# Will this change to a Trainium2 kernel pass its check?

The kernel runs 3 model parts in a row (lintf, moonenc, read2) on the 8 cores of one Trainium2 chip. It is written with Tile and Bass and kept as a source tree under src/, which a build step joins into one file. The check builds it, runs it in the instruction-level simulator with the race detector on, and compares the outputs with a reference. The source before the change passes.

## The change

~~~diff
--- a/src/common/consts.py
+++ b/src/common/consts.py
@@ -17,4 +17,9 @@
         p.memset(e.sb("m_qkT")[:], 0.0).then_inc(s, 1)
         p.wait_ge(s, 2)
         p.memset(e.sb("m_h2T")[96:105, :, :], 1.0).then_inc(s, 1)
+def table(e):
+    s, p = e.sem("const"), e.pool
+    with e.tc.tile_critical(name="zeros", done={(s, 12): [e.sb(f"tabT{k}")[:] for k in range(12)]}):
+        for k in range(12):
+            p.memset(e.sb(f"tabT{k}")[64:128, 4, :], 0.0).then_inc(s, 1)
 
--- a/src/common/exchange.py
+++ b/src/common/exchange.py
@@ -1,6 +1,6 @@
 ALL = [list(range(8))]
-def meet(e, outs, sems=1, ins=()):
-    return e.tc.collective(replica_groups=ALL, shared_outs=[o[:] for o in outs], shared_ins=list(ins), sems=sems)
+def meet(e, outs, sems=1, stream=None):
+    return e.tc.collective(replica_groups=ALL, shared_outs=[o[:] for o in outs], sems=sems, stream=stream)
 def gather(cc, out, src, pattern, slot=0):
     n = cc.remote_dma_broadcast_einops(out, src, remote_sem=cc.sems[slot], repeat=pattern)
     cc.wait_inc(cc.sems[slot], n, acquire=[out])
--- a/src/common/pipe.py
+++ b/src/common/pipe.py
@@ -5,10 +5,6 @@
         if k == 0 and begun is not None:
             last.then_inc(begun, 1)
     return last
-def keep_warm(pe, out, ident, rhs, n):
-    for _ in range(n):
-        last = pe.matmul(out, ident, rhs, start=True, stop=True)
-    return last
 def transposes(pe, blocks, ident):
     for out, src in blocks:
         n = src.shape[0]
--- a/src/common/sems.py
+++ b/src/common/sems.py
@@ -5,7 +5,6 @@
     "pe3": "in_s_ps a_sT",
     "pe4": "in_mix a_mix",
     "pe5": "in_mix_tp a_mix_tp u_ps",
-    "pe6": "in_warm a_warm s_warm g_warm",
     "dve0": "in_ln o_hn f_y a_rot b_y d_y s_m e_dg",
     "dve1": "in_hT_v o_hT0 m_y0 a_qkT1 s_acc e_out1",
     "dve5": "in_v a_mixT1",
--- /dev/null
+++ b/src/common/warm.py
@@ -0,0 +1,9 @@
+def fill(e, bank, n, last=False):
+    mask = e.sb("mask3")[:].rearrange("p b t -> p (b t)")
+    for _ in range(n):
+        product = e.pe.matmul(e.bank(bank, [128, 384]), e.sb("ident")[:], mask, start=True, stop=True)
+    if last:
+        product.then_inc(e.sem("warm"), 1)
+def claim(e, done, *banks):
+    done[(e.sem("warm"), 1)] = [e.sb("ident")[:], e.sb("mask3")[:], *(e.pairs[p][:] for p in sorted({k // 2 for k in banks}))]
+
--- a/src/lintf/front.py
+++ b/src/lintf/front.py
@@ -1,4 +1,5 @@
-from src.common import exchange, pipe
+from concourse import mybir
+from src.common import evac, exchange, warm
 from src.lintf import attend, norm_in, project, qkv
 def section(e):
     s, sb = e.sem, e.sb
@@ -21,13 +22,16 @@
         (s("in_mixn"), 9): [sb("den")[:]],
         (s("in_mix_tp"), 3): [sb("mixn")[:]],
         (s("in_mixT"), 3): [sb("mixT")[:], e.pairs[1][:]],
-        (s("in_warm"), 1): [sb("ident")[:], sb("mask3")[:], e.pairs[3][:]],
+        (s("in_spare"), 1): [sb("spare")[:]],
     }
     with e.tc.tile_critical(name="lintf_front", done=done):
         e.pool.memset(sb("vaug")[:, :, :, 64:65], 1.0).then_inc(s("in_one"), 1)
         e.pool.memset(sb("qz")[:], 0.0).then_inc(s("in_one"), 1)
         for eng in (e.pe, e.dve):
             eng.wait_ge(s("in_one"), 2)
+        warm.claim(e, done, 7)
+        warm.fill(e, 7, 20)
+        evac.table(e, mybir.ActivationFunctionType.Exp).then_inc(s("in_spare"), 1)
         norm_in.stats(e, 0)
         norm_in.stats(e, 1)
         norm_in.vectors(e, 0)
@@ -43,6 +47,7 @@
         norm_in.evacuate(e, 0)
         norm_in.flip(e, 1)
         norm_in.evacuate(e, 1)
+        warm.fill(e, 7, 5)
         qkv.project(e, 0)
         qkv.soften(e, 0)
         qkv.activate(e, 0)
@@ -63,7 +68,7 @@
         attend.turn(e, 1)
         attend.mix(e, 2)
         attend.turn(e, 2)
-        pipe.keep_warm(e.pe, e.bank(7, [128, 384]), sb("ident")[:], sb("mask3")[:].rearrange("p b t -> p (b t)"), 8).then_inc(s("in_warm"), 1)
+        warm.fill(e, 7, 17, last=True)
 def run(e):
     with exchange.meet(e, [e.sb("mix_r")]) as cc:
         section(e)
--- a/src/lintf/project.py
+++ b/src/lintf/project.py
@@ -1,5 +1,5 @@
 from concourse import mybir
-from src.common import evac, exchange, norms, pipe, stream
+from src.common import evac, exchange, norms, pipe, stream, warm
 from src.common.arena import BF
 from src.lintf import config as C
 from src.read2 import table
@@ -56,11 +56,14 @@
             e.sp.wait_ge(s("o_go"), 1)
             last = stream.feed(e, done, loads, n)
             project(e)
+            warm.fill(e, 4, 14)
             norm(e)
             carry(e, n)
             evac.table(e, ACTF.Gelu_apprx_tanh).then_inc(s("o_spare"), 1)
             table.claim(e, done, *units, banks=[4, 5, 6, 7])
             table.flips(e, *units, banks=[4, 5, 6, 7])
+            warm.claim(e, done, 0, 4)
+            warm.fill(e, 0, 16, last=True)
         for k in (0, 1):
             exchange.gather(cc, sb(f"h2T_a{k}")[:], sb("h2T")[:, k], "R p c t -> S p R c t", slot=k)
     return last
--- a/src/moonenc/handover.py
+++ b/src/moonenc/handover.py
@@ -1,5 +1,5 @@
 from concourse import mybir
-from src.common import evac, exchange
+from src.common import evac, exchange, warm
 from src.lintf import fold
 from src.moonenc import layer, norm
 from src.read2 import table
@@ -11,9 +11,11 @@
         (s("f_y"), 2): [sb("y0")[:], sb("xb")[:], e.pairs[0][:]],
         (s("f_spare"), 1): [sb("spare")[:], sb("power")[:]],
     }
-    with exchange.meet(e, [sb("m_hT_all")]) as cc:
+    with exchange.meet(e, [sb("m_hT_all")], stream="features") as cc:
         with e.tc.tile_critical(name="handover", done=done):
             fold.half(e, 0)
+            warm.claim(e, done, 6)
+            warm.fill(e, 6, 10, last=True)
             e.dve.wait_ge(s("f_y"), 1)
             norm.to_features(e, sb("y0")[:, 0:416], sb("m_hT")[:], sb("m_ga")[:, 0, :], 2, s("f_ln"), 0)
             fold.half(e, 1)
--- a/src/moonenc/layer.py
+++ b/src/moonenc/layer.py
@@ -1,12 +1,8 @@
 from concourse import mybir
-from src.common import evac, exchange, pipe, stream
+from src.common import evac, exchange, stream, warm
 from src.moonenc import attend, config as C, mlp, norm, qkv
 from src.read2 import table
 ACTF = mybir.ActivationFunctionType
-def warm(e, bank, n):
-    mask = e.sb("mask3")[:].rearrange("p b t -> p (b t)")
-    for _ in range(n):
-        pipe.keep_warm(e.pe, e.bank(bank, [128, 384]), e.sb("ident")[:], mask, 1).then_inc(e.sem("a_warm"), 1)
 def attention(e, loads, n, units):
     s, sb, tiles = e.sem, e.sb, C.TILES
     done = {
@@ -22,7 +18,6 @@
         (s("a_mix_tp"), 2): [sb("m_mixn")[:]],
         (s("a_cp"), 2): [],
         (s("a_mixT0"), 1): [sb("m_mixT")[:], e.pairs[3][:]], (s("a_mixT1"), 1): [sb("m_mixT")[:], e.pairs[3][:]],
-        (s("a_warm"), 13): [sb("ident")[:], sb("mask3")[:], e.pairs[1][:], e.pairs[2][:]],
         (s("a_spare"), 1): [sb("spare")[:], sb("power")[:]],
     }
     with exchange.meet(e, [sb("m_mix_r")]) as cc:
@@ -32,9 +27,10 @@
             for b in (0, 1):
                 qkv.project(e, b)
                 qkv.rotate(e, b)
-            warm(e, 4, 4)
+            warm.claim(e, done, 2, 4)
+            warm.fill(e, 4, 4)
             qkv.flip(e, 0)
-            warm(e, 4, 2)
+            warm.fill(e, 4, 2)
             qkv.flip(e, 1)
             attend.rowmax(e, 0)
             for j in range(tiles):
@@ -48,13 +44,13 @@
             attend.turn(e, 0)
             attend.mix(e, 5)
             attend.divide(e, 1)
-            warm(e, 2, 3)
+            warm.fill(e, 2, 3)
             attend.turn(e, 1)
-            warm(e, 2, 4)
             evac.table(e, ACTF.Gelu_apprx_tanh).then_inc(s("a_spare"), 1)
             if units[1]:
                 table.claim(e, done, *units, banks=[0, 1])
                 table.flips(e, *units, banks=[0, 1])
+            warm.fill(e, 2, 8, last=True)
         exchange.scatter(cc, sb("m_mix_r")[:], sb("m_mixT")[:], "R p (S t) -> S p R t", block=True)
     return n
 def block(e, layer, x, loads, n, mid, units, y0_all=None):
@@ -87,12 +83,16 @@
             mlp.carry(e, layer)
             mlp.up(e)
             mlp.down(e, out[:])
+            warm.claim(e, done, 0)
+            if not last:
+                warm.fill(e, 0, 10)
             if not last:
                 norm.to_features(e, sb("m_x")[:], sb("m_hT")[:], sb("m_ga")[:, layer + 1, :], 1, s("b_ln"), 8)
             evac.table(e, ACTF.Exp).then_inc(s("b_spare"), 1)
             if units[1]:
                 table.claim(e, done, *units, banks=[6, 7])
                 table.flips(e, *units, banks=[6, 7])
+            warm.fill(e, 0, 34 if last else 12, last=True)
         if last:
             exchange.gather(cc, got[:], out[:], "R p f -> S p R f")
         else:
--- a/src/read2/down.py
+++ b/src/read2/down.py
@@ -1,5 +1,5 @@
 from concourse import mybir
-from src.common import pipe
+from src.common import pipe, warm
 from src.common.arena import BF
 from src.read2 import config as C, norm
 ALU = mybir.AluOpType
@@ -31,6 +31,9 @@
     with e.tc.tile_critical(name="read_down", done=done):
         e.sp.wait_ge(s("d_t"), 2)
         project(e)
+        warm.claim(e, done, 4)
+        warm.fill(e, 4, 14)
         norm.rms(e, sb("r_y")[:], sb("r_h2")[:], sb("r_go")[:], 1, s("d_n"))
         flip(e)
+        warm.fill(e, 4, 4, last=True)
 
--- a/src/read2/gate.py
+++ b/src/read2/gate.py
@@ -1,5 +1,5 @@
 from concourse import mybir
-from src.common import pipe
+from src.common import pipe, warm
 from src.common.arena import BF
 from src.read2 import config as C, norm
 ALU, ACTF = mybir.AluOpType, mybir.ActivationFunctionType
@@ -40,14 +40,17 @@
         (s("g_n"), 4): [sb("r_x")[:], sb("r_sq")[:], sb("r_ss")[:], sb("r_gm")[:], sb("power")[:]],
         (s("g_t"), 2): [sb("r_h")[:], e.pairs[0][:]],
         (s("g_h"), 6): [sb("r_hT6")[:], sb("r_gu")[:], sb("r_a")[:], sb("r_hid")[:], sb("r_hidT")[:], e.pairs[0][:], e.pairs[1][:]],
-        (s("g_warm"), 1): [sb("ident")[:], sb("mask3")[:], e.pairs[2][:]],
+        (s("g_zero"), 1): [sb("r_hT")[:]],
     }
     with e.tc.tile_critical(name="read_gate", done=done):
+        warm.claim(e, done, 4)
+        e.pool.memset(sb("r_hT")[64:128, 4, :], 0.0).then_inc(s("g_zero"), 1)
+        e.pool.wait_ge(s("g_zero"), 1)
         intake(e)
         for eng in (e.act, e.dve):
             eng.wait_ge(s("g_in"), 2)
         norm.rms(e, sb("r_x")[:], sb("r_h")[:], sb("r_gm")[:], 0, s("g_n"))
         flip(e)
         hidden(e)
-        pipe.keep_warm(e.pe, e.bank(4, [128, 384]), sb("ident")[:], sb("mask3")[:].rearrange("p b t -> p (b t)"), 10).then_inc(s("g_warm"), 1)
+        warm.fill(e, 4, 14, last=True)
 
--- a/src/read2/readout.py
+++ b/src/read2/readout.py
@@ -1,5 +1,5 @@
 from concourse import mybir
-from src.common import pipe
+from src.common import pipe, warm
 from src.common.arena import BF
 from src.read2 import config as C
 ALU, ACTF, AX = mybir.AluOpType, mybir.ActivationFunctionType, mybir.AxisListType
@@ -11,8 +11,7 @@
         e.pe.wait_ge(e.sem("s_p"), g - 1)
     for n in (0, 1):
         ps, tabT, hT = e.bank(2 * (g % 2) + n, [128, 512]), e.sb(f"tabT{2 * g + n}"), e.sb("r_hT")
-        rows = [128, 128, 128, 128, 64]
-        last = pipe.accumulate(e.pe, ps, [(hT[:k, c, :], tabT[:k, c, :]) for c, k in enumerate(rows)])
+        last = pipe.accumulate(e.pe, ps, [(hT[:, c, :], tabT[:, c, :]) for c in range(5)])
     last.then_inc(e.sem("s_l"), 1)
 def weights(e, g):
     v, a, s, m, nm = e.dve, e.act, e.sem("s_m"), _max(e, g), e.sb("r_nm")[:, g : g + 1]
@@ -86,7 +85,6 @@
         (s("s_pT"), n): [e.pairs[2][:]],
         (s("s_o"), n): [sb("r_pT0")[:], sb("r_pT1")[:], *(sb(f"tab{k}")[:] for k in range(12))],
         (s("s_acc"), 2 * n): [sb("r_acc")[:], sb("r_al")[:], sb("r_send")[:], e.pairs[3][:]],
-        (s("s_warm"), 1): [sb("ident")[:], sb("mask3")[:], e.pairs[2][:]],
     }
     with e.tc.tile_critical(name="read_out", done=done):
         logits(e, 0)
@@ -105,5 +103,6 @@
             gather(e, g)
             add(e, g)
         e.pe.wait_ge(s("s_pT"), n)
-        pipe.keep_warm(e.pe, e.bank(4, [128, 384]), sb("ident")[:], sb("mask3")[:].rearrange("p b t -> p (b t)"), 44).then_inc(s("s_warm"), 1)
+        warm.claim(e, done, 4)
+        warm.fill(e, 4, 44, last=True)
 
--- a/src/schedule.py
+++ b/src/schedule.py
@@ -17,6 +17,7 @@
         n = stream.section(e, [*lintf.middle(ins), *moonenc.small(ins)], n, "load_middle")
         n = stream.section(e, table[:4], n, "load_table")
         front.run(e)
+        consts.table(e)
         n = project.run(e, [*lintf.late(ins), *table[4:8]], n, (0, 6))
         n = mlp.run(e, [*moonenc.up(ins, 0), *moonenc.bias(ins), *moonenc.qkv(ins, 0), *table[8:10]], n, (6, 2))
         handover.run(e, (8, 6))
~~~

## Review

The diff drops the names in_warm, a_warm, s_warm and g_warm from src/common/sems.py and uses e.sem("warm"), in_spare and g_zero instead. Which lines of src/ define or use names with warm, spare, g_zero or const, and does the semaphore table hold all that the new code asks for?

~~~text
$ grep -rnE 'warm|_spare|g_zero|"const"|r_hT\b|tabT|\bstream=|consts\.' src
src/schedule.py:12:        consts.build(e)
src/schedule.py:23:        consts.moon(e)
src/common/arena.py:60:    **rows(55296, *((f"tabT{k}", [128, 5, 512], BF) for k in range(12))),
src/common/arena.py:75:        ("r_acc", [128, 576], F32), ("r_h2", [128, 576], BF), ("r_hT", [128, 5, 128], BF),
src/common/pipe.py:8:def keep_warm(pe, out, ident, rhs, n):
src/common/consts.py:4:    ident, mask, s = e.sb("ident"), e.sb("mask3"), e.sem("const")
src/common/consts.py:14:    s, p = e.sem("const"), e.pool
src/common/sems.py:8:    "pe6": "in_warm a_warm s_warm g_warm",
src/common/sems.py:19:    "act3": "o_spare f_spare a_spare b_spare",
src/moonenc/handover.py:12:        (s("f_spare"), 1): [sb("spare")[:], sb("power")[:]],
src/moonenc/handover.py:20:            evac.table(e, mybir.ActivationFunctionType.Exp).then_inc(s("f_spare"), 1)
src/moonenc/layer.py:6:def warm(e, bank, n):
src/moonenc/layer.py:9:        pipe.keep_warm(e.pe, e.bank(bank, [128, 384]), e.sb("ident")[:], mask, 1).then_inc(e.sem("a_warm"), 1)
src/moonenc/layer.py:25:        (s("a_warm"), 13): [sb("ident")[:], sb("mask3")[:], e.pairs[1][:], e.pairs[2][:]],
src/moonenc/layer.py:26:        (s("a_spare"), 1): [sb("spare")[:], sb("power")[:]],
src/moonenc/layer.py:35:            warm(e, 4, 4)
src/moonenc/layer.py:37:            warm(e, 4, 2)
src/moonenc/layer.py:51:            warm(e, 2, 3)
src/moonenc/layer.py:53:            warm(e, 2, 4)
src/moonenc/layer.py:54:            evac.table(e, ACTF.Gelu_apprx_tanh).then_inc(s("a_spare"), 1)
src/moonenc/layer.py:74:    done[(s("b_spare"), 1)] = [sb("spare")[:], sb("power")[:]]
src/moonenc/layer.py:92:            evac.table(e, ACTF.Exp).then_inc(s("b_spare"), 1)
src/read2/down.py:21:    e.act.copy(e.sb("r_hT")[:, 0:4, :], ps[:, 0:4, :])
src/read2/down.py:22:    e.act.copy(e.sb("r_hT")[0:64, 4, :], ps[0:64, 4, :]).then_inc(e.sem("d_t"), 1)
src/read2/down.py:29:        (s("d_t"), 2): [sb("r_h2")[:], sb("r_hT")[:], sb("ident")[:], e.pairs[1][:]],
src/read2/readout.py:13:        ps, tabT, hT = e.bank(2 * (g % 2) + n, [128, 512]), e.sb(f"tabT{2 * g + n}"), e.sb("r_hT")
src/read2/readout.py:15:        last = pipe.accumulate(e.pe, ps, [(hT[:k, c, :], tabT[:k, c, :]) for c, k in enumerate(rows)])
src/read2/readout.py:81:        (s("s_l"), n): [sb("r_hT")[:], *(sb(f"tabT{k}")[:] for k in range(12))],
src/read2/readout.py:89:        (s("s_warm"), 1): [sb("ident")[:], sb("mask3")[:], e.pairs[2][:]],
src/read2/readout.py:108:        pipe.keep_warm(e.pe, e.bank(4, [128, 384]), sb("ident")[:], sb("mask3")[:].rearrange("p b t -> p (b t)"), 44).then_inc(s("s_warm"), 1)
src/read2/gate.py:43:        (s("g_warm"), 1): [sb("ident")[:], sb("mask3")[:], e.pairs[2][:]],
src/read2/gate.py:52:        pipe.keep_warm(e.pe, e.bank(4, [128, 384]), sb("ident")[:], sb("mask3")[:].rearrange("p b t -> p (b t)"), 10).then_inc(s("g_warm"), 1)
src/read2/table.py:10:        return blocks, [(e.sb(f"tabT{k}")[:, c : c + 2, :], ps)]
src/read2/table.py:13:    return blocks, [(e.sb(f"tabT{2 * g + n}")[0:64, 4, :], ps[:, n, :]) for n in (0, 1)]
src/read2/table.py:17:    kept = [*(e.pairs[p][:] for p in sorted({k // 2 for k in banks})), *(e.sb(f"tabT{k}")[:] for k in pieces)]
src/lintf/project.py:52:        (s("o_spare"), 1): [sb("spare")[:], sb("power")[:]],
src/lintf/project.py:61:            evac.table(e, ACTF.Gelu_apprx_tanh).then_inc(s("o_spare"), 1)
src/lintf/front.py:24:        (s("in_warm"), 1): [sb("ident")[:], sb("mask3")[:], e.pairs[3][:]],
src/lintf/front.py:66:        pipe.keep_warm(e.pe, e.bank(7, [128, 384]), sb("ident")[:], sb("mask3")[:].rearrange("p b t -> p (b t)"), 8).then_inc(s("in_warm"), 1)
~~~

The grep shows that warm, in_spare and g_zero stand in no table line; src/common/sems.py:8 holds the four old names and line 19 the other spares. From the hunk in src/common/sems.py: how does e.sem turn a name into a semaphore, and does a name outside the table give a fresh one?

~~~text
$ cat -n src/common/sems.py | sed -n '1,60p'
1	SHARED = {
2	    "pe0": "in_tp o_ps m_up f_ps a_qkv b_o d_ps s_l e_ps",
3	    "pe1": "in_qk_ps o_tp m_dn a_qk_tp b_up s_t",
4	    "pe2": "in_v_ps a_s b_dn s_o",
5	    "pe3": "in_s_ps a_sT",
6	    "pe4": "in_mix a_mix",
7	    "pe5": "in_mix_tp a_mix_tp u_ps",
8	    "pe6": "in_warm a_warm s_warm g_warm",
9	    "dve0": "in_ln o_hn f_y a_rot b_y d_y s_m e_dg",
10	    "dve1": "in_hT_v o_hT0 m_y0 a_qkT1 s_acc e_out1",
11	    "dve5": "in_v a_mixT1",
12	    "dve2": "in_qk a_max",
13	    "dve3": "in_mixn a_mixn",
14	    "dve4": "in_hn s_sum",
15	    "act0": "in_hT_a o_hT1 m_gelu a_qkT0 b_hid s_p e_out0",
16	    "act1": "in_elu m_y1 a_p s_al",
17	    "act2": "in_mixT a_mixT0 s_pT",
18	    "act4": "a_cp u_ev",
19	    "act3": "o_spare f_spare a_spare b_spare",
20	    "pool0": "in_vec o_xb",
21	    "pool1": "in_xb b_xb",
22	    "pool2": "in_rstd",
23	    "chain0": "o_ln f_ln b_ln g_n d_n e_c",
24	    "chain1": "g_h d_t",
25	}
26	OF = {name: shared for shared, names in SHARED.items() for name in names.split()}
~~~

From the grep's lines of src/common/arena.py: the group tabT0 to tabT11 begins at byte 55296 (line 60), and r_hT stands at line 75. Where do tabT and r_hT lie in SBUF, and which other tensors share the bytes of r_hT and of the twelve tabT pieces?

~~~text
$ cat -n src/common/arena.py | sed -n '1,80p'
1	from concourse import mybir
2	BF, F32 = mybir.dt.bfloat16, mybir.dt.float32
3	SIZE = 212480
4	def rows(at, *specs):
5	    out = {}
6	    for name, shape, dtype in specs:
7	        n = 2 if dtype is BF else 4
8	        for d in shape[1:]:
9	            n *= d
10	        out[name] = (at, shape, dtype)
11	        at += n + 31 & ~31
12	    out["end"] = (at, None, None)
13	    return out
14	LINTF_FRONT = rows(
15	    55296,
16	    *((f"x{g}", [128, 2, 1024], BF) for g in range(3)),
17	    *((f"hn{i}", [128, 1024], BF) for i in range(6)),
18	    ("hT", [128, 8, 768], BF),
19	    ("wq", [128, 8, 128], BF), ("wk", [128, 8, 128], BF), ("wv", [128, 8, 128], BF),
20	    ("qz", [128, 2, 768], BF), ("kT", [128, 768], BF), ("vaug", [128, 6, 2, 65], BF),
21	    ("elu0", [128, 2, 256], F32), ("elu1", [128, 2, 256], F32),
22	    ("mixn", [128, 6, 128], BF), ("mixT", [128, 768], BF),
23	    ("in_st", [128, 6, 2, 6], F32), ("in_mv", [128, 6, 2], F32), ("den", [128, 4], F32),
24	)
25	LINTF_SCORES = rows(LINTF_FRONT["hn0"][0], *((f"sT{g}{h}", [128, 1408], BF) for g in range(2) for h in range(2)))
26	LINTF_MID = rows(
27	    116736,
28	    ("w_o", [128, 8, 1024], BF),
29	    ("w_mup", [128, 8, 512], BF), ("w_mdown", [128, 4, 1024], BF),
30	    ("h2T_a0", [128, 8, 8, 48], BF), ("h2T_a1", [128, 8, 8, 48], BF), ("hidT", [128, 4, 768], BF),
31	    ("yT0", [128, 8, 4, 96], BF), ("yT1", [128, 8, 4, 96], BF),
32	    ("yr0", [128, 8, 4, 96], BF), ("yr1", [128, 8, 4, 96], BF),
33	    ("mix_r", [128, 8, 96], BF),
34	    ("x_own", [96, 1024], BF), ("row", [96, 1024], BF), ("xb", [96, 1024], F32), ("res", [96, 1024], F32),
35	    ("h2n", [96, 1024], BF), ("h2T", [128, 2, 8, 48], BF),
36	)
37	LINTF_OUT = rows(LINTF_MID["h2n"][0], ("y0", [96, 1024], BF))
38	MOON_W = {
39	    **rows(116736, ("mw_up", [128, 4, 1664], BF), ("m_bdown", [96, 2, 416], BF), ("mw_qkv", [104, 4, 3, 52], BF)),
40	    **rows(133120, ("mw_o", [52, 8, 416], BF)),
41	    **rows(149504, ("mw_down", [128, 13, 416], BF)),
42	}
43	MOON = rows(
44	    161792,
45	    ("m_n", [96, 416], BF), ("m_hT", [104, 4, 96], BF), ("m_hT_all", [104, 4, 768], BF),
46	    ("m_qk", [128, 6, 2, 52], BF), ("m_rot", [128, 8, 3, 2, 16], F32),
47	    ("m_qkT", [128, 2, 768], BF), ("m_vaug", [128, 6, 53], BF), ("m_negm", [128, 6], BF), ("m_inv", [128, 6], F32),
48	    ("r_gm", [128, 576], BF), ("r_go", [128, 576], BF),
49	)
50	MOON_LATE = rows(
51	    180224,
52	    *((f"m_pT{k}", [128, 768], BF) for k in range(3)),
53	    ("m_mixn", [128, 6, 52], BF), ("m_mixT", [52, 768], BF), ("m_mix_r", [52, 8, 96], BF),
54	    ("m_hid", [128, 13, 96], BF), ("m_h2T", [128, 4, 96], BF),
55	)
56	MOON_X = rows(192512, ("m_x", [96, 416], F32), ("m_xb", [96, 416], F32))
57	MOON_OUT = rows(161792 + 832 + 768, ("y1_all", [96, 8, 416], BF), ("m_y", [96, 416], BF))
58	TABLE = {
59	    **rows(0, *((f"tab{k}", [128, 4, 576], BF) for k in range(12))),
60	    **rows(55296, *((f"tabT{k}", [128, 5, 512], BF) for k in range(12))),
61	}
62	READ_W = {
63	    **rows(139776, ("r_wd1", [96, 8, 576], BF)),
64	    **rows(196096, ("r_wd0", [96, 8, 576], BF), ("r_gu", [96, 6, 2, 192], BF)),
65	}
66	READ = {
67	    **rows(
68	        170880,
69	        ("r_x", [128, 576], BF), ("r_h", [128, 576], BF), ("r_hT6", [96, 6, 128], BF), ("r_a", [128, 192], F32),
70	        ("r_hid", [128, 192], BF), ("r_hidT", [96, 2, 128], BF), ("r_ss", [128, 2], F32),
71	    ),
72	    **rows(
73	        116736,
74	        *((f"r_p{k}", [128, 1024], BF) for k in range(2)), *((f"r_pT{k}", [128, 8, 128], BF) for k in range(2)),
75	        ("r_acc", [128, 576], F32), ("r_h2", [128, 576], BF), ("r_hT", [128, 5, 128], BF),
76	    ),
77	    **rows(149504, ("r_o", [128, 8, 576], BF), ("r_send", [128, 576], BF)),
78	    **rows(
79	        180224,
80	        ("r_hidT_all", [96, 8, 2, 128], BF), *((f"r_dg{k}", [128, 128], BF) for k in range(8)), ("r_out", [128, 576], BF),
~~~

No name of the diff's new semaphores stands in src/common/sems.py, so the resolver is elsewhere. The arena puts r_hT after r_h2 in the group at 116736, the same start as mw_up, and tabT at 55296, the same start as x0 to x2. Which lines define e.sem, e.sb and e.bank?

~~~text
$ grep -rnE 'def (sem|sb|bank|table|place|take|drop|free|open|close)|OF\b|SHARED|arena\.|READ\b|TABLE\b|MOON_W|MOON_OUT|LINTF_FRONT|LINTF_MID|self\.pairs|def power|"power"|"r_sq"|clear' src
src/schedule.py:10:    y0_all = nc.dram_tensor("y0_all", [768, 1024], arena.BF)
src/schedule.py:11:    with nc.sbuf_tensor("arena", [128, arena.SIZE], mybir.dt.uint8), tc.manual_schedule():
src/common/arena.py:14:LINTF_FRONT = rows(
src/common/arena.py:25:LINTF_SCORES = rows(LINTF_FRONT["hn0"][0], *((f"sT{g}{h}", [128, 1408], BF) for g in range(2) for h in range(2)))
src/common/arena.py:26:LINTF_MID = rows(
src/common/arena.py:37:LINTF_OUT = rows(LINTF_MID["h2n"][0], ("y0", [96, 1024], BF))
src/common/arena.py:38:MOON_W = {
src/common/arena.py:57:MOON_OUT = rows(161792 + 832 + 768, ("y1_all", [96, 8, 416], BF), ("m_y", [96, 416], BF))
src/common/arena.py:58:TABLE = {
src/common/arena.py:66:READ = {
src/common/arena.py:81:        ("r_sq", [128, 576], F32), ("r_m", [128, 6], F32), ("r_nm", [128, 6], F32), ("r_al", [128, 6], F32), ("r_s", [128, 6], F32),
src/common/arena.py:87:    LINTF_MID["end"][0],
src/common/arena.py:94:    ("power", [128, 1], F32), ("spare", [128, 1], F32), ("o_st", [96, 2, 6], F32), ("o_mv", [96, 2], F32),
src/common/arena.py:97:for part in (LINTF_FRONT, LINTF_SCORES, LINTF_MID, LINTF_OUT, CONST, MOON_W, MOON, MOON_LATE, MOON_X, MOON_OUT, TABLE, READ_W, READ):
src/common/arena.py:99:assert MOON_W["end"][0] <= 160320 and MOON["end"][0] <= 180224 and MOON_LATE["end"][0] <= 192512 and LINTF_FRONT["end"][0] <= 116736 and CONST["end"][0] <= SIZE, (LINTF_FRONT["end"], CONST["end"])
src/common/evac.py:7:def table(e, func):
src/common/evac.py:8:    return e.act.activation(e.sb("spare")[:], e.sb("power")[:], func)
src/common/consts.py:5:    with e.tc.tile_critical(name="consts", done={(s, 5): [ident[:], mask[:], e.sb("power")[:]]}):
src/common/consts.py:9:        p.memset(e.sb("power")[:], -0.5).then_inc(s, 1)
src/common/env.py:8:        self.pairs = arena.psum(nc)
src/common/env.py:9:    def sb(self, name):
src/common/env.py:11:            offset, shape, dtype = arena.PLAN[name]
src/common/env.py:14:    def sem(self, name):
src/common/env.py:15:        name = sems.OF.get(name, name)
src/common/env.py:19:    def bank(self, k, shape, dtype=arena.F32):
src/common/env.py:20:        pair = self.pairs[k // 2][:] if dtype is arena.F32 else self.pairs[k // 2][:].bitcast(dtype)
src/common/sems.py:1:SHARED = {
src/common/sems.py:26:OF = {name: shared for shared, names in SHARED.items() for name in names.split()}
src/moonenc/handover.py:12:        (s("f_spare"), 1): [sb("spare")[:], sb("power")[:]],
src/moonenc/norm.py:10:    norms.rstd(e.pool, mv, C.EPS, e.sb("power")[:], sem, n + 2)
src/moonenc/layer.py:26:        (s("a_spare"), 1): [sb("spare")[:], sb("power")[:]],
src/moonenc/layer.py:74:    done[(s("b_spare"), 1)] = [sb("spare")[:], sb("power")[:]]
src/read2/down.py:28:        (s("d_n"), 4): [sb("r_y")[:], sb("r_sq")[:], sb("r_ss")[:], sb("r_go")[:], sb("power")[:]],
src/read2/norm.py:6:    e.act.activation(e.sb("r_sq")[:], x, ACTF.Square, accum_out=ss).then_inc(sem, 1)
src/read2/norm.py:10:    p.tensor_tensor(ss, ss, e.sb("power")[:], ALU.pow).then_inc(sem, 1)
src/read2/gate.py:40:        (s("g_n"), 4): [sb("r_x")[:], sb("r_sq")[:], sb("r_ss")[:], sb("r_gm")[:], sb("power")[:]],
src/read2/plan.py:3:def table(ins):
src/build.py:181:    def place(name):
src/lintf/norm_in.py:17:    norms.rstd(e.pool, e.sb("in_mv")[:, i], C.EPS, e.sb("power")[:], e.sem("in_rstd"), 2 * i)
src/lintf/project.py:24:    norms.rstd(p, mv, C.EPS, e.sb("power")[:], e.sem("o_ln"), 4)
(42 lines in all)
~~~

From the diff's hunk in src/read2/gate.py, which calls norm.rms and names r_x, r_sq, r_ss and power beside the new r_hT memset: which engines, semaphores and bytes does norm.rms use, and does its row or scratch extent touch r_hT?

~~~text
$ cat -n src/read2/norm.py | sed -n '1,40p'
1	from concourse import mybir
2	from src.read2 import config as C
3	ALU, ACTF = mybir.AluOpType, mybir.ActivationFunctionType
4	def rms(e, x, out, gain, k, sem):
5	    ss, p = e.sb("r_ss")[:, k : k + 1], e.pool
6	    e.act.activation(e.sb("r_sq")[:], x, ACTF.Square, accum_out=ss).then_inc(sem, 1)
7	    p.wait_ge(sem, 1)
8	    p.tensor_scalar(ss, ss, 1.0 / C.WIDTH, C.EPS, ALU.mult, ALU.add).then_inc(sem, 1)
9	    p.wait_ge(sem, 2)
10	    p.tensor_tensor(ss, ss, e.sb("power")[:], ALU.pow).then_inc(sem, 1)
11	    e.dve.wait_ge(sem, 3)
12	    e.dve.scalar_tensor_tensor(out, x, ss, gain, ALU.mult, ALU.mult).then_inc(sem, 1)
~~~

src/read2/norm.py:4-12 shows the chain: act writes r_sq and r_ss, pool works on r_ss, dve reads x and writes out; r_hT is not touched. The sem resolver at src/common/env.py:14-15 falls back to the bare name. From the src/read2/gate.py hunk: which banks and engines do intake, flip and hidden use around the pool memset and bank 4 fill?

~~~text
$ cat -n src/read2/gate.py | sed -n '1,56p'
1	from concourse import mybir
2	from src.common import pipe
3	from src.common.arena import BF
4	from src.read2 import config as C, norm
5	ALU, ACTF = mybir.AluOpType, mybir.ActivationFunctionType
6	def intake(e):
7	    y, x = e.sb("y1_all"), e.sb("r_x")
8	    for lo, n in ((0, 416), (416, 160)):
9	        last = e.dve.tensor_copy(x[0:96, lo : lo + n], y[:, 0, 0:n])
10	    last.then_inc(e.sem("g_in"), 1)
11	    for lo, n in ((0, 416), (416, 160)):
12	        last = e.act.copy(x[96:128, lo : lo + n], y[0:32, 1, 0:n])
13	    last.then_inc(e.sem("g_in"), 1)
14	def flip(e):
15	    ps = e.bank(0, [96, 6, 128], BF)
16	    e.pe.wait_ge(e.sem("g_n"), 4)
17	    pipe.transposes(e.pe, [(ps[:, c, :], e.sb("r_h")[:, c::6]) for c in range(C.KC6)], e.sb("ident")[:]).then_inc(e.sem("g_t"), 1)
18	    e.dve.wait_ge(e.sem("g_t"), 1)
19	    e.dve.tensor_copy(e.sb("r_hT6")[:], ps).then_inc(e.sem("g_t"), 1)
20	def hidden(e):
21	    ps, a, hid, s = e.bank(1, [128, 2, 192]), e.sb("r_a"), e.sb("r_hid"), e.sem("g_h")
22	    e.pe.wait_ge(e.sem("g_t"), 2)
23	    w = e.sb("r_gu")[:].rearrange("p c n h -> p c (n h)")
24	    pipe.accumulate(e.pe, ps.rearrange("p n h -> p (n h)"), [(e.sb("r_hT6")[:, c, :], w[:, c, :]) for c in range(C.KC6)]).then_inc(s, 1)
25	    e.act.wait_ge(s, 1)
26	    e.act.activation(a[:], ps[:, 0, :], ACTF.Tanh, scale=0.5).then_inc(s, 1)
27	    e.dve.wait_ge(s, 2)
28	    e.dve.scalar_tensor_tensor(a[:], a[:], 1.0, ps[:, 0, :], ALU.add, ALU.mult).then_inc(s, 1)
29	    e.dve.wait_ge(s, 3)
30	    e.dve.scalar_tensor_tensor(hid[:], a[:], 0.5, ps[:, 1, :], ALU.mult, ALU.mult).then_inc(s, 1)
31	    flat = e.bank(2, [96, 2, 128], BF)
32	    e.pe.wait_ge(s, 4)
33	    pipe.transposes(e.pe, [(flat[:, m, :], hid[:, 96 * m : 96 * m + 96]) for m in (0, 1)], e.sb("ident")[:]).then_inc(s, 1)
34	    e.act.wait_ge(s, 5)
35	    e.act.copy(e.sb("r_hidT")[:], flat).then_inc(s, 1)
36	def section(e):
37	    s, sb = e.sem, e.sb
38	    done = {
39	        (s("g_in"), 2): [sb("y1_all")[:]],
40	        (s("g_n"), 4): [sb("r_x")[:], sb("r_sq")[:], sb("r_ss")[:], sb("r_gm")[:], sb("power")[:]],
41	        (s("g_t"), 2): [sb("r_h")[:], e.pairs[0][:]],
42	        (s("g_h"), 6): [sb("r_hT6")[:], sb("r_gu")[:], sb("r_a")[:], sb("r_hid")[:], sb("r_hidT")[:], e.pairs[0][:], e.pairs[1][:]],
43	        (s("g_warm"), 1): [sb("ident")[:], sb("mask3")[:], e.pairs[2][:]],
44	    }
45	    with e.tc.tile_critical(name="read_gate", done=done):
46	        intake(e)
47	        for eng in (e.act, e.dve):
48	            eng.wait_ge(s("g_in"), 2)
49	        norm.rms(e, sb("r_x")[:], sb("r_h")[:], sb("r_gm")[:], 0, s("g_n"))
50	        flip(e)
51	        hidden(e)
52	        pipe.keep_warm(e.pe, e.bank(4, [128, 384]), sb("ident")[:], sb("mask3")[:].rearrange("p b t -> p (b t)"), 10).then_inc(s("g_warm"), 1)
~~~

From the src/read2/down.py hunk, which puts 14 bank 4 matmuls between project and norm.rms and four after flip: which banks hold the products of project and flip, which engines read them, and does a PE wait stand between those reads and the new writes?

~~~text
$ cat -n src/read2/down.py | sed -n '1,40p'
1	from concourse import mybir
2	from src.common import pipe
3	from src.common.arena import BF
4	from src.read2 import config as C, norm
5	ALU = mybir.AluOpType
6	def project(e):
7	    for n in (0, 1):
8	        cols, ps = slice(C.HALF * n, C.HALF * n + C.HALF), e.bank(n, [128, C.HALF])
9	        pairs = [(e.sb("r_hidT_all")[:, r, m, :], e.sb(f"r_wd{r // 4}")[:, (2 * r + m) % 8, cols]) for r in range(8) for m in (0, 1)]
10	        pipe.accumulate(e.pe, ps, pairs).then_inc(e.sem("d_ps"), 1)
11	        e.dve.wait_ge(e.sem("d_ps"), n + 1)
12	        e.dve.tensor_tensor(e.sb("r_y")[:, cols], ps, e.sb("r_x")[:, cols], ALU.add).then_inc(e.sem("d_y"), 1)
13	    for eng in (e.act, e.dve):
14	        eng.wait_ge(e.sem("d_y"), 2)
15	def flip(e):
16	    ps, h = e.bank(2, [128, 5, 128], BF), e.sb("r_h2")
17	    e.pe.wait_ge(e.sem("d_n"), 4)
18	    blocks = [(ps[:, c, :], h[:, 128 * c : 128 * c + 128]) for c in range(4)] + [(ps[0:64, 4, :], h[:, 512:576])]
19	    pipe.transposes(e.pe, blocks, e.sb("ident")[:]).then_inc(e.sem("d_t"), 1)
20	    e.act.wait_ge(e.sem("d_t"), 1)
21	    e.act.copy(e.sb("r_hT")[:, 0:4, :], ps[:, 0:4, :])
22	    e.act.copy(e.sb("r_hT")[0:64, 4, :], ps[0:64, 4, :]).then_inc(e.sem("d_t"), 1)
23	def run(e):
24	    s, sb = e.sem, e.sb
25	    done = {
26	        (s("d_ps"), 2): [sb("r_hidT_all")[:], sb("r_wd0")[:], sb("r_wd1")[:]],
27	        (s("d_y"), 2): [e.pairs[0][:], sb("r_x")[:]],
28	        (s("d_n"), 4): [sb("r_y")[:], sb("r_sq")[:], sb("r_ss")[:], sb("r_go")[:], sb("power")[:]],
29	        (s("d_t"), 2): [sb("r_h2")[:], sb("r_hT")[:], sb("ident")[:], e.pairs[1][:]],
30	    }
31	    with e.tc.tile_critical(name="read_down", done=done):
32	        e.sp.wait_ge(s("d_t"), 2)
33	        project(e)
34	        norm.rms(e, sb("r_y")[:], sb("r_h2")[:], sb("r_go")[:], 1, s("d_n"))
35	        flip(e)
~~~

From the hunks in src/moonenc/layer.py and src/moonenc/handover.py, the fills go to banks 0, 2, 4 and 6. Which lines of src/moonenc name a bank or a PSUM pair, and what does each done entry say frees those pairs, so that a shared bank in up, down, to_features and fold can be seen?

~~~text
$ grep -rnE 'bank|pairs|pe\.wait_ge' src/moonenc
src/moonenc/handover.py:9:        (s("f_ln"), 7): [sb("m_st")[:], sb("m_mv")[:], sb("m_n")[:], sb("m_ga")[:], e.pairs[1][:], sb("m_hT")[:]],
src/moonenc/handover.py:11:        (s("f_y"), 2): [sb("y0")[:], sb("xb")[:], e.pairs[0][:]],
src/moonenc/handover.py:21:            table.claim(e, done, *units, banks=[4, 5, 6, 7])
src/moonenc/handover.py:22:            table.flips(e, *units, banks=[4, 5, 6, 7])
src/moonenc/norm.py:6:def to_features(e, x, out, gain, bank, sem, n):
src/moonenc/norm.py:13:    ps = e.bank(bank, [104, 4, 96], BF)
src/moonenc/norm.py:14:    e.pe.wait_ge(sem, n + 5)
src/moonenc/layer.py:6:def warm(e, bank, n):
src/moonenc/layer.py:9:        pipe.keep_warm(e.pe, e.bank(bank, [128, 384]), e.sb("ident")[:], mask, 1).then_inc(e.sem("a_warm"), 1)
src/moonenc/layer.py:17:        (s("a_max"), tiles): [e.pairs[0][:]],
src/moonenc/layer.py:19:        (s("a_p"), tiles): [e.pairs[1][:], e.pairs[2][:]],
src/moonenc/layer.py:24:        (s("a_mixT0"), 1): [sb("m_mixT")[:], e.pairs[3][:]], (s("a_mixT1"), 1): [sb("m_mixT")[:], e.pairs[3][:]],
src/moonenc/layer.py:25:        (s("a_warm"), 13): [sb("ident")[:], sb("mask3")[:], e.pairs[1][:], e.pairs[2][:]],
src/moonenc/layer.py:56:                table.claim(e, done, *units, banks=[0, 1])
src/moonenc/layer.py:57:                table.flips(e, *units, banks=[0, 1])
src/moonenc/layer.py:67:        (s("b_ln"), chain): [x[:], sb("m_st")[:], sb("m_mv")[:], sb("m_n")[:], sb("m_gm")[:], e.pairs[0][:], sb("ident")[:]],
src/moonenc/layer.py:70:        (s("b_hid"), 3): [e.pairs[1][:], e.pairs[2][:]],
src/moonenc/layer.py:72:        (s("b_y"), 1): [sb("m_xb")[:], sb("m_x")[:], out[:], e.pairs[2][:]],
src/moonenc/layer.py:84:            table.claim(e, done, *mid, banks=[6, 7], act_only=True)
src/moonenc/layer.py:85:            table.flips_on_act(e, mid[0], 0, mid[1], banks=[6, 7])
src/moonenc/layer.py:94:                table.claim(e, done, *units, banks=[6, 7])
src/moonenc/layer.py:95:                table.flips(e, *units, banks=[6, 7])
src/moonenc/mlp.py:6:    ps = e.bank(0, [96, 416])
src/moonenc/mlp.py:16:    e.pe.wait_ge(e.sem("b_ln"), 8)
src/moonenc/mlp.py:18:        ps = e.bank(2 + k, [128, hi - lo, 96])
src/moonenc/mlp.py:25:    ps, hid, w = e.bank(5, [96, 416]), e.sb("m_hid"), e.sb("mw_down")
src/moonenc/mlp.py:28:            e.pe.wait_ge(e.sem("b_hid"), m // 5 + 1)
src/moonenc/attend.py:7:    qkT, ps = e.sb("m_qkT"), e.bank(0, [128, 768])
src/moonenc/attend.py:11:            e.pe.wait_ge(e.sem(f"a_qkT{b}"), 1)
src/moonenc/attend.py:13:        e.pe.wait_ge(e.sem("a_max"), j)
src/moonenc/attend.py:20:    pair = e.bank(2 + 2 * (j % 2), [128, 6, 128])
src/moonenc/attend.py:22:    pe.wait_ge(e.sem("a_max"), j + 1)
src/moonenc/attend.py:24:        pe.wait_ge(e.sem("a_p"), j - 1)
src/moonenc/attend.py:34:    pT, ps = e.sb(f"m_pT{j % 3}"), e.bank(6 + j // 4, [128, 4, 53])
src/moonenc/attend.py:35:    e.pe.wait_ge(e.sem("a_p"), j + 1)
src/moonenc/attend.py:39:    ps, inv = e.bank(6 + b, [128, hi - lo, 53]), e.sb("m_inv")[:, lo:hi]
src/moonenc/attend.py:46:    flat, rows = e.bank(6 + b, [52, hi - lo, 128], BF), e.sb("m_mixn")
src/moonenc/attend.py:47:    e.pe.wait_ge(e.sem("a_mixn"), 2 * b + 2)
src/moonenc/qkv.py:7:    ps, hT, w = e.bank(b, [128, 3, 156]), e.sb("m_hT_all"), e.sb("mw_qkv")
src/moonenc/qkv.py:14:    ps = e.bank(b, [128, 3, 3, 52])
(43 lines in all)
~~~

In src/read2/down.py project uses banks 0 and 1 and flip bank 2, and in src/read2/gate.py the banks are 0, 1 and 2, so bank 4 is apart from them. In src/moonenc, down uses bank 5, and the block's fills of bank 0, which mlp.py:6 names too, stand after mlp.down. From the stream hunk in src/common/exchange.py: which library lines define collective and what stream selects?

~~~text
$ grep -rnE 'def collective|stream: ?(str|Optional)|[^a-z_]stream[^a-z_s].*(collective|order|semaphore|sem|barrier)|(collective|order|barrier).*[^a-z_]stream[^a-z_s]|stream=|def tile_critical' lib/concourse
(library or docs, not printed)
~~~

The hunks in src/lintf/front.py and src/lintf/project.py put fills in banks 7, 4 and 0, and src/lintf holds other users of those banks. Which lines of src/lintf name a bank, a PSUM pair or a PE wait, and which of them lie on banks 0, 4, 6 and 7 before or after the fills?

~~~text
$ grep -rnE 'bank\(|e\.pairs|pe\.wait_ge|banks=|in_spare' src/lintf
src/lintf/norm_in.py:23:    halves = [e.bank(bank + b, [128, 4, 256], BF) for b in (0, 1)]
src/lintf/norm_in.py:25:        pe.wait_ge(e.sem("in_hT_a"), 1)
src/lintf/norm_in.py:28:        pe.wait_ge(e.sem("in_hn"), i + 1)
src/lintf/norm_in.py:41:        src, fn = e.bank(bank + b, [128, 4, 256], BF), evac.affine_v if on_dve else evac.affine_a
src/lintf/mlp.py:10:        ps, hT = e.bank(4 + u % 4, [128, 8, 48]), e.sb(f"h2T_a{n}")
src/lintf/mlp.py:12:            pe.wait_ge(e.sem("m_gelu"), u - 3)
src/lintf/mlp.py:21:        ps = e.bank(d % 4, [128, 384])
src/lintf/mlp.py:22:        pe.wait_ge(e.sem("m_gelu"), 4 * n + 4)
src/lintf/mlp.py:24:            pe.wait_ge(e.sem(f"m_y{n}"), c - 1)
src/lintf/mlp.py:36:        (s("m_gelu"), 8): [sb("vec2")[:], e.pairs[2][:], e.pairs[3][:]],
src/lintf/mlp.py:39:        (s("m_y0"), 8): [sb("yT1")[:], e.pairs[0][:], e.pairs[1][:]], (s("m_y1"), 8): [sb("yT1")[:], e.pairs[0][:], e.pairs[1][:]],
src/lintf/mlp.py:47:            table.claim(e, done, *units, banks=[4, 5, 6, 7])
src/lintf/mlp.py:48:            table.flips(e, *units, banks=[4, 5, 6, 7])
src/lintf/project.py:12:        cols, ps = slice(512 * n, 512 * n + 512), e.bank(n, [96, 512])
src/lintf/project.py:27:    e.pe.wait_ge(e.sem("o_hn"), 1)
src/lintf/project.py:29:        ps = e.bank(2 + b, [128, 4, 96], BF)
src/lintf/project.py:45:        (s("o_ln"), 6): [sb("o_st")[:], e.pairs[0][:]],
src/lintf/project.py:48:        (s("o_hT0"), 1): [sb("h2T")[:], e.pairs[1][:], sb("vec2")[:]],
src/lintf/project.py:49:        (s("o_hT1"), 1): [sb("h2T")[:], e.pairs[1][:], sb("vec2")[:]],
src/lintf/project.py:62:            table.claim(e, done, *units, banks=[4, 5, 6, 7])
src/lintf/project.py:63:            table.flips(e, *units, banks=[4, 5, 6, 7])
src/lintf/front.py:11:        (s("in_hT_v"), 2): [e.pairs[0][:], sb("vec")[:]], (s("in_hT_a"), 3): [e.pairs[0][:], sb("vec")[:]],
src/lintf/front.py:16:        (s("in_qk"), 3): [sb("elu0")[:], sb("elu1")[:], sb("vec")[:], e.pairs[0][:], e.pairs[3][:]],
src/lintf/front.py:17:        (s("in_v"), 3): [sb("bv")[:], e.pairs[0][:], e.pairs[3][:]],
src/lintf/front.py:19:        (s("in_s0"), 6): [e.pairs[2][:], sb("mask3")[:]], (s("in_s1"), 6): [e.pairs[2][:], sb("mask3")[:]],
src/lintf/front.py:23:        (s("in_mixT"), 3): [sb("mixT")[:], e.pairs[1][:]],
src/lintf/front.py:24:        (s("in_warm"), 1): [sb("ident")[:], sb("mask3")[:], e.pairs[3][:]],
src/lintf/front.py:66:        pipe.keep_warm(e.pe, e.bank(7, [128, 384]), sb("ident")[:], sb("mask3")[:].rearrange("p b t -> p (b t)"), 8).then_inc(s("in_warm"), 1)
src/lintf/fold.py:5:    ps, yr = e.bank(k, [96, 512]), e.sb(f"yr{k}")
src/lintf/attend.py:8:    pe.wait_ge(e.sem("in_qk"), g + 1)
src/lintf/attend.py:10:        pe.wait_ge(e.sem("in_v"), 1)
src/lintf/attend.py:15:            ps, left = e.bank(4 + u % 2, [128, 512], F32), e.sem(f"in_s{u % 2}")
src/lintf/attend.py:17:                pe.wait_ge(left, u // 2)
src/lintf/attend.py:32:    ps = e.bank(2, [128, 4, 65], F32)
src/lintf/attend.py:33:    pe.wait_ge(e.sem("in_v"), g + 1)
src/lintf/attend.py:35:        pe.wait_ge(e.sem("in_mixn"), 3 * g)
src/lintf/attend.py:37:        pe.wait_ge(e.sem("in_hT_v"), 1)
src/lintf/attend.py:38:        pe.wait_ge(e.sem("in_hT_a"), 2)
src/lintf/attend.py:42:            pe.wait_ge(e.sem(f"in_s{b}"), (units + 1 - b) // 2)
src/lintf/attend.py:56:    pe, flat, mixn = e.pe, e.bank(3, [128, 2, 128], BF), e.sb("mixn")[:, 2 * g : 2 * g + 2, :]
(47 lines in all)
~~~

In src/lintf project uses banks n and 2+b, and front's done entries put pairs 3 under in_qk and in_v; the value of norm_in's bank is still open. The grep in lib/concourse pointed to lib/concourse/bass.py:1300 and :1456 for streams. Which banks do norm_in.flip and qkv take, so that front's five bank 7 matmuls can be weighed?

~~~text
$ grep -rnE 'bank[^s]|in_hT|in_hn' src/lintf
src/lintf/norm_in.py:20:    norms.normalize(e.dve, e.sb(f"hn{i}")[:], e.sb(f"x{i // 2}")[:, i % 2, :], e.sb("in_mv")[:, i]).then_inc(e.sem("in_hn"), 1)
src/lintf/norm_in.py:22:    pe, ident, bank = e.pe, e.sb("ident"), 2 * (g % 2)
src/lintf/norm_in.py:23:    halves = [e.bank(bank + b, [128, 4, 256], BF) for b in (0, 1)]
src/lintf/norm_in.py:25:        pe.wait_ge(e.sem("in_hT_a"), 1)
src/lintf/norm_in.py:28:        pe.wait_ge(e.sem("in_hn"), i + 1)
src/lintf/norm_in.py:34:    vec, hT, bank = e.sb("vec"), e.sb("hT"), 2 * (g % 2)
src/lintf/norm_in.py:41:        src, fn = e.bank(bank + b, [128, 4, 256], BF), evac.affine_v if on_dve else evac.affine_a
src/lintf/norm_in.py:47:            last.then_inc(e.sem("in_hT_v" if on_dve else "in_hT_a"), 1)
src/lintf/mlp.py:10:        ps, hT = e.bank(4 + u % 4, [128, 8, 48]), e.sb(f"h2T_a{n}")
src/lintf/mlp.py:21:        ps = e.bank(d % 4, [128, 384])
src/lintf/project.py:12:        cols, ps = slice(512 * n, 512 * n + 512), e.bank(n, [96, 512])
src/lintf/project.py:29:        ps = e.bank(2 + b, [128, 4, 96], BF)
src/lintf/front.py:9:        (s("in_hn"), 6): [sb("in_mv")[:], *(sb(f"x{g}")[:] for g in range(3))],
src/lintf/front.py:11:        (s("in_hT_v"), 2): [e.pairs[0][:], sb("vec")[:]], (s("in_hT_a"), 3): [e.pairs[0][:], sb("vec")[:]],
src/lintf/front.py:66:        pipe.keep_warm(e.pe, e.bank(7, [128, 384]), sb("ident")[:], sb("mask3")[:].rearrange("p b t -> p (b t)"), 8).then_inc(s("in_warm"), 1)
src/lintf/fold.py:5:    ps, yr = e.bank(k, [96, 512]), e.sb(f"yr{k}")
src/lintf/attend.py:15:            ps, left = e.bank(4 + u % 2, [128, 512], F32), e.sem(f"in_s{u % 2}")
src/lintf/attend.py:32:    ps = e.bank(2, [128, 4, 65], F32)
src/lintf/attend.py:37:        pe.wait_ge(e.sem("in_hT_v"), 1)
src/lintf/attend.py:38:        pe.wait_ge(e.sem("in_hT_a"), 2)
src/lintf/attend.py:56:    pe, flat, mixn = e.pe, e.bank(3, [128, 2, 128], BF), e.sb("mixn")[:, 2 * g : 2 * g + 2, :]
src/lintf/qkv.py:10:    qk, v = e.bank(BANKS[g], [128, 2, 256], F32), e.bank(BANKS[g] + 1, [128, 2, 128], F32)
src/lintf/qkv.py:12:        pe.wait_ge(e.sem("in_hT_v"), g)
src/lintf/qkv.py:13:    pe.wait_ge(e.sem("in_hT_a"), g + 1)
src/lintf/qkv.py:22:    a, vec, elu, qk = e.act, e.sb("vec"), e.sb(f"elu{g % 2}"), e.bank(BANKS[g], [128, 2, 256], F32)
src/lintf/qkv.py:35:    qk, ps_v = e.bank(BANKS[g], [128, 2, 256], F32), e.bank(BANKS[g] + 1, [128, 2, 2, 64], F32)
~~~

The stream of the handover exchange and the send of mixT, whose arena bytes tabT10 overlaps, are both open, from src/common/exchange.py and src/common/arena.py. What do docs/ say of a collective's stream, its source's release after a remote send, and the deps of a tile_critical?

~~~text
$ grep -rnE '[^a-z]stream[^a-z]|shared_ins|release.*(source|src)|tile_critical.*(done|wait|access|engine)|done=' docs
(library or docs, not printed)
~~~

The last lines showed norm_in on banks 0 to 3 and qkv on a BANKS table whose values were not printed; docs/trainium-docs/programming-models/02-tile.md says that counts listed in done= start from the section's entry. When a sent source is released was not shown. Does the changed kernel pass with those points open?

## Verdict

1. The change adds PE fills under one semaphore, warm, zeroes rows 64 to 127 of r_hT and tabT chunk 4, and gives the handover collective its own stream.
2. Counts: src/common/env.py:15 falls back to the bare name. The Tile page says counts start from a section's entry, so reuse of warm and const likely holds.
3. Banks: read2 gate and down use banks 0, 1 and 2 beside fill bank 4. In moonenc, PE waits for b_ln 8 at mlp.py:16 before bank 0 is refilled, and down uses bank 5. In project, PE waits for o_hn at line 27, likely after the bank 0 reads. In front, norm_in uses banks 0 to 3; the BANKS values in qkv stay open, but the five fills stand before qkv.project and the last 17 after attend.
4. Zeros: the r_hT chunk 4 memset does not meet the bytes act.copy writes at down.py:21-22. Pool waits for g_zero before the pool steps of norm.py:7-10, so counts 2 to 4 of g_n follow the zeros, and flip waits for 4 at gate.py:16.
5. Weightiest risk: tabT10 shares bytes with mixT, which the exchange may still send when consts.table runs. Tile's own waits likely cover it; this is open.
6. The stream's effect on m_hT_all is open, likely only separate barrier semaphores.
7. Nothing read makes a hazard fire, so passing weighs most.

Forecast: passes.

## The check

~~~text
tile_stack_lintf_moonenc_read2.py: 38 modules, 1341 lines
Relative error of output 0 in the simulator: 3.109e-03
Relative error of output 1 in the simulator: 3.564e-03
Relative error of output 2 in the simulator: 8.972e-03
1 passed
~~~

## What the pass rests on

The changed kernel passed, with relative errors of at most 8.972e-03. The grep in docs/ pointed to lines 135 to 160 of docs/trainium-docs/programming-models/02-tile.md for done. Does a count listed in done cover every engine's earlier work on its tile, or must the kernel order it, as pool.wait_ge on g_zero in src/read2/gate.py does?

~~~text
$ cat -n docs/trainium-docs/programming-models/02-tile.md | sed -n '116,166p'
(library or docs, not printed)
~~~

For a section with done=, Tile adds waits on earlier work on the tensors that a body instruction touches, and holds later code that depends on a listed tile until that tile's value, while the same page leaves other orders to the kernel from line 166 on. Which of those duties bears on r_hT, listed under g_zero in the changed gate and under d_t in src/read2/down.py, and on the fills' listed pairs?

~~~text
$ cat -n docs/trainium-docs/programming-models/02-tile.md | sed -n '166,200p'
(library or docs, not printed)
~~~

Lines 147 to 171 of the page leave true values and order inside a body to the kernel; they name nothing that makes g_zero decisive for r_hT. The tabT zeros share bytes with x1 and x2, so the place of consts.table is the stronger candidate. In src/schedule.py, what stands before and after that line, and when are x0 to x2 loaded?

~~~text
$ cat -n src/schedule.py | sed -n '1,40p'
1	from concourse import bass, mybir
2	from src.common import arena, consts, stream
3	from src.common.env import Env
4	from src.lintf import front, mlp, plan as lintf, project
5	from src.moonenc import handover, layer, plan as moonenc
6	from src.read2 import plan as read2, run as read2_run
7	def run(tc, ins, outs):
8	    e = Env(tc, ins, outs)
9	    nc, table = tc.nc, read2.table(ins)
10	    y0_all = nc.dram_tensor("y0_all", [768, 1024], arena.BF)
11	    with nc.sbuf_tensor("arena", [128, arena.SIZE], mybir.dt.uint8), tc.manual_schedule():
12	        consts.build(e)
13	        n = stream.section(e, lintf.first(ins), 0, "load_first")
14	        n = stream.section(e, lintf.vectors(ins), n, "load_vectors", e.act)
15	        own = nc.sync.partition_id() * 96
16	        nc.sync.dma_start(e.sb("x_own")[:], ins["lintf_x"][bass.ds(own, 96), :])
17	        n = stream.section(e, [*lintf.middle(ins), *moonenc.small(ins)], n, "load_middle")
18	        n = stream.section(e, table[:4], n, "load_table")
19	        front.run(e)
20	        consts.table(e)
21	        n = project.run(e, [*lintf.late(ins), *table[4:8]], n, (0, 6))
22	        n = mlp.run(e, [*moonenc.up(ins, 0), *moonenc.bias(ins), *moonenc.qkv(ins, 0), *table[8:10]], n, (6, 2))
23	        handover.run(e, (8, 6))
24	        consts.moon(e)
25	        n = layer.attention(e, [*moonenc.out(ins, 0), *moonenc.down(ins, 0), *table[10:12], *read2.down(ins)[1:]], n, (14, 2))
26	        n = layer.block(e, 0, e.sb("y0"), [*moonenc.qkv(ins, 1), *read2.gains(ins)], n, (16, 3), (19, 6), y0_all)
27	        n = layer.attention(e, [*moonenc.out(ins, 1), *moonenc.up(ins, 1), *moonenc.down(ins, 1)], n, (25, 0))
28	        n = layer.block(e, 1, e.sb("m_x"), [*read2.gate(ins), *read2.down(ins)[:1]], n, (25, 3), (28, 2))
29	        read2_run.before(e)
30	        nc.sync.dma_start(outs[0][:, :], y0_all[:, :])
31	        nc.sync.dma_start(outs[1][:, :].rearrange("(r p) f -> p r f", p=96), e.sb("y1_all")[:])
32	        read2_run.after(e)
33	        nc.sync.dma_start(outs[2][:, :], e.sb("r_out")[:])
~~~

From the names x0 to x2 and front in src/lintf: the arena gives tabT0 chunk 4 bytes that lie inside x1, since x0 takes 4096 bytes from 55296. Which lines of src/lintf load the x tiles, and which lines of front and norm_in read them after the load?

~~~text
$ grep -rnE '"x|f"x|xs?\[|x\{|stats\(|def front|load' src/lintf
src/lintf/norm_in.py:14:def stats(e, i):
src/lintf/norm_in.py:15:    norms.moments(e.dve, e.sb(f"x{i // 2}")[:, i % 2, :], e.sb("in_st")[:, i], e.sb("in_mv")[:, i], e.sem("in_ln"), 2 * i)
src/lintf/norm_in.py:20:    norms.normalize(e.dve, e.sb(f"hn{i}")[:], e.sb(f"x{i // 2}")[:, i % 2, :], e.sb("in_mv")[:, i]).then_inc(e.sem("in_hn"), 1)
src/lintf/mlp.py:31:def run(e, loads, n, units):
src/lintf/mlp.py:44:            n = stream.feed(e, done, loads, n)
src/lintf/project.py:8:    e.pool.tensor_tensor(e.sb("xb")[:], e.sb("x_own")[:], e.sb("row")[:], ALU.add).then_inc(e.sem("in_xb"), 1)
src/lintf/project.py:10:    v, res, xb, st = e.dve, e.sb("res"), e.sb("xb"), e.sb("o_st")
src/lintf/project.py:17:        last = v.bn_stats(st[:, n, :], res[:, cols])
src/lintf/project.py:40:    p.tensor_tensor(e.sb("xb")[:], e.sb("res")[:], e.sb("row")[:], ALU.add).then_inc(e.sem("o_xb"), 1)
src/lintf/project.py:41:def run(e, loads, n, units):
src/lintf/project.py:50:        (s("o_xb"), 1): [sb("xb")[:], sb("row")[:], sb("res")[:]],
src/lintf/project.py:57:            last = stream.feed(e, done, loads, n)
src/lintf/front.py:10:        (s("in_hn"), 6): [sb("in_mv")[:], *(sb(f"x{g}")[:] for g in range(3))],
src/lintf/front.py:15:        (s("in_xb"), 1): [sb("x_own")[:], sb("row")[:], sb("xb")[:]],
src/lintf/front.py:35:        norm_in.stats(e, 0)
src/lintf/front.py:36:        norm_in.stats(e, 1)
src/lintf/front.py:40:            norm_in.stats(e, i)
src/lintf/plan.py:15:    x = [(f"x{g}", x[g]) for g in range(3)]
src/lintf/plan.py:18:    return [x[0], x[1], wq, x[2], wk, wv, *bias, ("bv", _bcast(ins["lintf_b_v"], 128))]
src/lintf/fold.py:11:    e.dve.tensor_tensor(e.sb("y0")[:, cols], ps, e.sb("xb")[:, cols], ALU.add).then_inc(e.sem("f_y"), 1)
~~~

src/schedule.py has consts.table at line 20, right after front.run at line 19, and the loads of lines 13 to 18 stand ahead. src/lintf/norm_in.py:15 reads x1. tabT0 chunk 4 starts at 55296 plus 4 times 1024 bytes, which is where x1 starts after 4096 bytes of x0. Does swapping lines 19 and 20 break the kernel?

The change is safe only while the tabT zeros come after the last use of the front's tensors on the same bytes. Chunk 4 of tabT0 begins at 55296 + 4 * 1024 = 59392, and x1 begins at 55296 + 2 * 1024 * 2 = 59392. With consts.table ahead of front.run, the memset overwrites the first 1024 bytes of rows 64 to 127 of the loaded x1. Tile orders the two accesses, so no race is expected; norm_in.stats then reads x1 bytes last written through tabT0, which the simulator should refuse as a bad read.

~~~diff
--- a/src/schedule.py
+++ b/src/schedule.py
@@ -16,8 +16,8 @@
         nc.sync.dma_start(e.sb("x_own")[:], ins["lintf_x"][bass.ds(own, 96), :])
         n = stream.section(e, [*lintf.middle(ins), *moonenc.small(ins)], n, "load_middle")
         n = stream.section(e, table[:4], n, "load_table")
+        consts.table(e)
         front.run(e)
-        consts.table(e)
         n = project.run(e, [*lintf.late(ins), *table[4:8]], n, (0, 6))
         n = mlp.run(e, [*moonenc.up(ins, 0), *moonenc.bias(ins), *moonenc.qkv(ins, 0), *table[8:10]], n, (6, 2))
         handover.run(e, (8, 6))
~~~

Likely a bad read: the run should stop in the lintf front, likely at the DVE statistics of x1 in norm_in.stats, with a message that x1's bytes are potentially conflicting with tabT0.

~~~text
tile_stack_lintf_moonenc_read2.py: 38 modules, 1341 lines
E   concourse.bass_interp.WorkerFailure: Worker process crashed during simulation: 1 (exit code 1), 2 (exit code 1), 3 (exit code 1), 4 (exit code 1), 5 (exit code 1), 6 (exit code 1), 7 (exit code 1), 8 (exit code 1)
E   Worker 1 raised RuntimeError: Attempt to read data for sbuf tensor timed_kernel/x1_114 (id: 11) accessed memory that's potentially conflicting with
E     - timed_kernel/tabT0_200 (debug: Some(OpDebugInfo(OpDebugInfoData { op_name: None, tensorizer_id: None, filename: Some("tile_stack_lintf_moonenc_read2.py"), lineno: Some(143), bass_funcname: Some("common_env__Env.sb"), kernel_name: Some("test_tile_stack_lintf_moonenc_read2:timed_kernel"), 
E    [len(self.mem_ids) = 166]
E   caused by RuntimeError: in instruction I-303: OpDebugInfo(OpDebugInfoData { op_name: None, tensorizer_id: None, filename: Some("tile_stack_lintf_moonenc_read2.py"), lineno: Some(320), bass_funcname: Some("common_norms__moments"), kernel_name: Some("test_tile_stack_lintf_moonenc_read2:timed_kernel"), 
E   (The other workers' errors are in this exception's `raised`, and on stderr.)
1 failed
~~~

## Why

The readout in src/read2/readout.py now reads all 128 rows of chunk 4 of r_hT and tabT; the change zeroes rows 64 to 127 of both, in src/read2/gate.py and in consts.table, which runs after front.run. That place matters because tabT0 chunk 4 and x1 both begin at byte 59392 of the arena. The changed kernel passed; with the two calls swapped, all eight workers crashed, and worker 1 reported in norms.moments a read of x1 potentially conflicting with tabT0. The runs do not isolate the wait on g_zero, the banks of the warm fills, the send of mixT or the features stream. In these runs the kernel held where the writes to tabT0 came after front's reads of x1, and failed where a tabT0 write stood between x1's load and those reads.

Read before the verdict: src/common/sems.py:1-60, src/common/arena.py:1-80, src/read2/norm.py:1-40, src/read2/gate.py:1-56, src/read2/down.py:1-40.
